# Will this change to a Trainium2 kernel pass its check?

The kernel runs 3 model parts in a row (sdxl, openelm, qwen317) on the 8 cores of one Trainium2 chip. It is written with Tile and Bass and kept as a source tree under src/, which a build step joins into one file. The check builds it, runs it in the instruction-level simulator with the race detector on, and compares the outputs with a reference. The source before the change passes.

## The change

~~~diff
--- a/src/common/exchange.py
+++ b/src/common/exchange.py
@@ -20,9 +20,10 @@
             assert self.k.arena.regions[name].last >= self.k.arena.now, f"{name} is gone, its packets may not be"
             self.sent[local] = self.cc.wait_inc(local, inc, acquire_for_writing=[src], block_collective=True)
             self.waits.append(self.sent[local].ins)
-    def gates(self):
+    def gates(self, early=False):
         waits, self.arrivals = self.arrivals, []
-        return [self.sent.get(local, arrival) for local, arrival in waits], [arrival for _, arrival in waits]
+        sent = [self.sent.get(local, arrival) for local, arrival in waits]
+        return sent, sent if early else [arrival for _, arrival in waits]
     def close(self):
         self.settle()
         assert not self.local, f"{len(self.local)} sends less than planned"
--- a/src/common/stream.py
+++ b/src/common/stream.py
@@ -4,7 +4,7 @@
         return [(out, src)]
     return [(out[:, m], src[:, m]) for m in range(src.shape[1])]
 class Stream:
-    def __init__(self, k, loads, depth=8):
+    def __init__(self, k, loads, depth=12):
         self.k, self.todo, self.count, self.gates, self.small = k, list(loads), 0, [], []
         self.sections = []
         self.sems = [k.tc.alloc_semaphore(f"stream{n}") for n in range(depth)]
--- a/src/openelm/qkv.py
+++ b/src/openelm/qkv.py
@@ -40,6 +40,7 @@
     nc.scalar.activation(k.tile("o_small")[:, 7:8], k.minus_half[:], ACT.Exp)
     nc.vector.tensor_reduce(out=k.tile("o_qk_small")[:, 0:3], in_=sq[:, 0:3, :], axis=X, op=ALU.add)
     rotate(k, ps, slice(0, 3))
+    k.exchange.settle()
     k.filler.take(2)
     pq = k.bank("tr", [P, 3, P], BF16)
     for h in range(3):
--- a/src/qwen317/ffn.py
+++ b/src/qwen317/ffn.py
@@ -21,6 +21,7 @@
         down = lambda c, mt, n=n: downs[6 * n + mt][:, 512 * c : 512 * c + 512]
         parts.append((part, ([part[:, c, :] for c in range(2)], lambda mt: hid[:, mt, :], down, len(cfg.MTS), 512)))
     pipeline.ups(k, "mm", [k.whole("q_hT_all"), hid, *tiles("up"), *downs], first, TURNS, parts, 2)
+    k.nc.gpsimd.tensor_copy(k.tile("q_loaded")[0:1, :], hT[0:1, 0, 0:1])
     k.nc.gpsimd.tensor_copy(k.tile("q_loaded")[0:1, :], downs[-1][0:1, 0:1])
     loaded()
     for n, name in enumerate(("q_part_all", "q_part_all:1")):
--- a/src/schedule.py
+++ b/src/schedule.py
@@ -20,7 +20,7 @@
 from src.sdxl import config as cfg
 from src.sdxl.plan import REGIONS, USES
 LOADS = [
-    "s_wk", "s_wv", "s_wq", "s_mem", "s_wckv", "s_wo",
+    "s_wk", "s_wv", "s_wq", "s_wo", "s_mem", "s_wckv",
     *[f"s_w{n}{j}{part}" for n in ("cq", "co") for part in range(2) for j in range(2)],
     *[f"s_w{n}{j}" for n in ("gate", "up", "down") for j in range(2)],
     "o_wq0", "o_wq1", "o_wkv", "o_wo0", "o_wo1", "o_wo2", *[f"o_w{n}{c}" for n in ("gate", "up", "down") for c in range(2)],
@@ -29,8 +29,8 @@
 def at(k, stage):
     k.arena.now = AT[stage]
     k.stream.pump()
-def resume(k, stage):
-    k.stream.gate(k.exchange.gates())
+def resume(k, stage, early=False):
+    k.stream.gate(k.exchange.gates(early))
     at(k, stage)
 def sdxl(k):
     load.columns(k)
@@ -99,7 +99,7 @@
     o_qkv.run(k)
     at(k, "o_kv")
     o_qkv.share_kv(k)
-    resume(k, "o_attn")
+    resume(k, "o_attn", early=True)
     o_attn.attend(k)
     at(k, "o_wo")
     o_attn.project(k)
@@ -122,7 +122,7 @@
     at(k, "q_in")
     q_inputs.run(k, y1)
     k.exchange.settle()
-    k.stream.gate(k.exchange.gates())
+    k.stream.gate(k.exchange.gates(early=True))
     k.filler.drain()
     o_ffn.send_parts(k, 1)
 def qwen(k):
--- a/src/sdxl/plan.py
+++ b/src/sdxl/plan.py
@@ -34,7 +34,7 @@
     *[region(f"s_w{n}", [10, 320], BF16, "start", "s_qkv") for n in "qkv"],
     region("s_mem", [2048], BF16, "start", "s_ckv"),
     region("s_wckv", [2, 16, 160], BF16, "start", "s_ckv"),
-    region("s_wo", [3, 1280], BF16, "start", "s_attn", "s_attn"),
+    region("s_wo", [3, 1280], BF16, "start", "s_attn"),
     *[region(f"s_wcq{j}{part}", [2 + part, 1280], BF16, "start", "s_cq", ("s_attn", "s_oproj")[j * part]) for j in range(2) for part in range(2)],
     *[region(f"s_wco{j}{part}", [2 + part, 1280], BF16, "s_attn", "s_co", "s_oproj") for j in range(2) for part in range(2)],
     *[region(f"s_w{n}{j}", [5, 640], BF16, "s_oproj", "o_wo") for n in ("gate", "up") for j in range(2)],
~~~

## Review

The diff adds an early argument to Exchange.gates, which swaps arrival waits for sent waits in the second list it returns. This read opens src/common/exchange.py, named by the first hunk, to ask who sets sent, what arrivals holds, and what settle waits for.

~~~text
$ cat -n src/common/exchange.py | sed -n '1,60p'
1	from concourse import mybir
2	from concourse.replica_groups import get_cc_xor_peer_info
3	from src.common.core import CORES
4	GROUPS = [list(range(CORES))]
5	PIECES = {"s_op_all": 2, "s_part_all1": 2, "s_part_all0": 2, "q_part_all": 2}
6	class Exchange:
7	    def __init__(self, k):
8	        self.k, self.block, self.cc, self.sems, self.flying, self.sent, self.arrivals = k, None, None, {}, [], {}, []
9	        self.waits = []
10	    def open(self, sends):
11	        uses = self.k.arena.uses.values()
12	        names = [f"{u.name}:{n}" if n else u.name for u in uses for n in range(PIECES.get(u.name, 1))]
13	        tiles = [self.k.tile(n) for n in dict.fromkeys(u.buffer for u in uses)]
14	        self.block = self.k.tc.collective(replica_groups=GROUPS, shared_outs=[t[:] for t in tiles], sems=len(names) + sends)
15	        self.cc = self.block.__enter__()
16	        self.sems, self.local = dict(zip(names, self.cc.sems)), list(self.cc.sems[len(names) :])
17	    def settle(self, count=None):
18	        now, self.flying = (self.flying, []) if count is None else (self.flying[:count], self.flying[count:])
19	        for name, local, inc, src in now:
20	            assert self.k.arena.regions[name].last >= self.k.arena.now, f"{name} is gone, its packets may not be"
21	            self.sent[local] = self.cc.wait_inc(local, inc, acquire_for_writing=[src], block_collective=True)
22	            self.waits.append(self.sent[local].ins)
23	    def gates(self):
24	        waits, self.arrivals = self.arrivals, []
25	        return [self.sent.get(local, arrival) for local, arrival in waits], [arrival for _, arrival in waits]
26	    def close(self):
27	        self.settle()
28	        assert not self.local, f"{len(self.local)} sends less than planned"
29	        self.block.__exit__(None, None, None)
30	    def _broadcast(self, name, src, dst, critical, **form):
31	        dst, local = self.k.tile(name)[:] if dst is None else dst, self.local.pop()
32	        inc = self.cc.remote_dma_broadcast_einops(dst, src, remote_sem=self.sems[name], local_sem=local, **form)
33	        self._announce(name, inc, local, self.k.nc.gpsimd.remote_dma_broadcast_local_sem_inc, src, dst, critical)
34	    def _announce(self, name, inc, local, local_inc, src, dst, critical=True):
35	        source = next(n for n, t in self.k.tiles.items() if t.tensor.name == src.tensor.name)
36	        self.flying.append((source, local, local_inc, src))
37	        arrival = self.cc.wait_inc(self.sems[name], inc, acquire=[dst])
38	        self.waits.append(arrival.ins)
39	        if critical:
40	            self.arrivals.append((local, arrival))
41	    def gather(self, name, src, pattern, dst=None, critical=True):
42	        self._broadcast(name, src, dst, critical, repeat=pattern)
43	    def scatter(self, name, src, pattern, dst=None, critical=True):
44	        self._broadcast(name, src, dst, critical, rearrange=pattern)
45	    def swap(self, name, src):
46	        dst, sem, local = self.k.tile(name)[:], self.sems[name], self.local.pop()
47	        for arm in self.k.tc.SwitchCoreId([mybir.EngineType.Pool], n=128):
48	            peer = get_cc_xor_peer_info(arm.logical, 1)
49	            engines = bin(peer.peer_dma_mask).count("1")
50	            self.cc.remote_dma(dst, src, remote_sem=sem, local_sem=local, pid=peer.peer_pid, routing_id=peer.peer_routing_id, dma_engine_mask=peer.peer_dma_mask)
51	        self._announce(name, engines, local, engines, src, dst)
52	    def to_first(self, name, src):
53	        dst, sem = self.k.tile(name)[0 : src.shape[0]], self.sems[name]
54	        for arm in self.k.tc.SwitchCoreId([mybir.EngineType.Pool], n=128):
55	            rank = arm.logical % CORES
56	            if rank:
57	                peer = get_cc_xor_peer_info(arm.logical, rank)
58	                self.cc.remote_dma(dst[:, rank, :], src, remote_sem=sem, pid=peer.peer_pid, routing_id=peer.peer_routing_id, dma_engine_mask=peer.peer_dma_mask)
59	            else:
60	                peers = [get_cc_xor_peer_info(arm.logical + r, r) for r in range(1, CORES)]
~~~

Lines 17 to 25 answer it: settle at 21 fills sent, _announce at 40 appends arrivals, and gates falls back to the arrival where a local is not yet settled. The Stream class in src/common/stream.py, from the second hunk, is next: what do the two lists passed to Stream.gate guard, and how are the depth semaphores used?

~~~text
$ cat -n src/common/stream.py | sed -n '1,70p'
1	from src.common.order import after
2	def by_block(out, src):
3	    if len(src.shape) < 3 or src.ap[1][0] == src.shape[-1]:
4	        return [(out, src)]
5	    return [(out[:, m], src[:, m]) for m in range(src.shape[1])]
6	class Stream:
7	    def __init__(self, k, loads, depth=8):
8	        self.k, self.todo, self.count, self.gates, self.small = k, list(loads), 0, [], []
9	        self.sections = []
10	        self.sems = [k.tc.alloc_semaphore(f"stream{n}") for n in range(depth)]
11	    def gate(self, gates):
12	        self.gates = gates
13	    def start(self, small=3):
14	        k, (name, parts) = self.k, self.todo.pop(0)
15	        tile, sem = k.tile(name), self.sems[self.count % len(self.sems)]
16	        self.count += 1
17	        pieces = [piece for part, src in parts for piece in by_block(part(tile), src)]
18	        with k.tc.tile_critical(name=f"load_{name}", done={(sem, 16 * len(pieces)): [tile]}) as section:
19	            for part, src in pieces:
20	                k.nc.sync.dma_start(out=part, in_=src).then_inc(sem, 16)
21	        self.sections = [*self.sections[1 - len(self.sems) :], section]
22	        for inst in self.gates[0] if self.gates else ():
23	            after(k.tc, section, inst.ins, "the stream pauses for an exchange")
24	        self.gates = self.gates[-1:]
25	        for _ in range(min(small, len(self.small))):
26	            self.small.pop(0)()
27	    def flush(self):
28	        while self.small:
29	            self.small.pop(0)()
30	    def pump(self, until=None):
31	        k = self.k
32	        while self.todo and k.arena.regions[self.todo[0][0]].load <= k.arena.now:
33	            name = self.todo[0][0]
34	            self.start()
35	            if name == until:
36	                break
~~~

Lines 22 to 24 answer it: the first load waits on the first list and later loads on the last list, and semaphores rotate by count at line 15. Line 21 keeps as many sections as the depth. Where are sections, gates, settle, resume and semaphore allocations used across src, and where does after come from?

~~~text
$ grep -rnE '\.sections|gates\(|\.gate\(|settle\(|resume\(|alloc_semaphore|def after|def loaded|exchange\.waits|Stream\(|\.pump\(|\.open\(' src
src/sdxl/selfattn.py:71:    k.exchange.settle()
src/sdxl/ffn.py:21:    k.exchange.settle()
src/sdxl/ffn.py:41:    k.exchange.settle()
src/qwen317/ffn.py:16:    pipeline.gates(k, "mm", [k.whole("q_hT_all"), *tiles("gate")], first, TURNS)
src/schedule.py:31:    k.stream.pump()
src/schedule.py:32:def resume(k, stage):
src/schedule.py:33:    k.stream.gate(k.exchange.gates())
src/schedule.py:42:    k.exchange.open(sends=19)
src/schedule.py:48:    k.stream.pump(until="s_wq")
src/schedule.py:63:    k.exchange.settle(2)
src/schedule.py:65:    resume(k, "s_oproj")
src/schedule.py:67:    k.exchange.settle()
src/schedule.py:76:    resume(k, "s_ffn1")
src/schedule.py:85:    resume(k, "s_red1")
src/schedule.py:94:    k.stream.pump()
src/schedule.py:102:    resume(k, "o_attn")
src/schedule.py:109:    k.exchange.settle(2)
src/schedule.py:111:    resume(k, "o_ffn0")
src/schedule.py:113:    k.exchange.settle(3)
src/schedule.py:114:    k.stream.gate(k.exchange.gates())
src/schedule.py:124:    k.exchange.settle()
src/schedule.py:125:    k.stream.gate(k.exchange.gates())
src/schedule.py:140:    o_ffn.store(k, 1, "sa", behind=[*k.exchange.waits, *k.stream.sections])
src/schedule.py:149:        k.stream = Stream(k, [(name, loads[name]) for name in LOADS])
src/common/stream.py:9:        self.sections = []
src/common/stream.py:10:        self.sems = [k.tc.alloc_semaphore(f"stream{n}") for n in range(depth)]
src/common/stream.py:21:        self.sections = [*self.sections[1 - len(self.sems) :], section]
src/common/order.py:21:def after(tc, later, earlier, reason):
src/common/exchange.py:17:    def settle(self, count=None):
src/common/exchange.py:23:    def gates(self):
src/common/exchange.py:27:        self.settle()
src/common/pipeline.py:5:        self.pe, self.act, self.dve = (k.tc.alloc_semaphore(f"pipeline_{n}") for n in ("pe", "act", "dve"))
src/common/pipeline.py:103:def gates(k, group, reads, first, turns):
src/openelm/attn.py:51:    k.exchange.settle()
~~~

The grep shows sections used at src/schedule.py:140, settle(2) at 63 and 109, settle(3) at 113, and a settle at src/openelm/attn.py:51. Since the diff adds a settle and moves loads, src/schedule.py is read: which load order and stages result?

~~~text
$ cat -n src/schedule.py | sed -n '20,99p'
20	from src.sdxl import config as cfg
21	from src.sdxl.plan import REGIONS, USES
22	LOADS = [
23	    "s_wk", "s_wv", "s_wq", "s_mem", "s_wckv", "s_wo",
24	    *[f"s_w{n}{j}{part}" for n in ("cq", "co") for part in range(2) for j in range(2)],
25	    *[f"s_w{n}{j}" for n in ("gate", "up", "down") for j in range(2)],
26	    "o_wq0", "o_wq1", "o_wkv", "o_wo0", "o_wo1", "o_wo2", *[f"o_w{n}{c}" for n in ("gate", "up", "down") for c in range(2)],
27	    *[f"q_wgate{j}" for j in range(6)], *[f"q_wup{j}" for j in range(6)], *[f"q_wdown{n}{m}" for n in range(2) for m in range(6)],
28	]
29	def at(k, stage):
30	    k.arena.now = AT[stage]
31	    k.stream.pump()
32	def resume(k, stage):
33	    k.stream.gate(k.exchange.gates())
34	    at(k, stage)
35	def sdxl(k):
36	    load.columns(k)
37	    k.find_index()
38	    load.x_tiles(k)
39	    consts.early(k, cfg.EPS)
40	    qkv.prepare(k)
41	    load.pad(k)
42	    k.exchange.open(sends=19)
43	    consts.moves(k)
44	    consts.sums(k)
45	    small = vectors.load(k) + load.own_rows(k)
46	    k.later = o_load.rope_inputs(k) + o_load.mask_inputs(k) + o_load.gains(k)
47	    k.nc.gpsimd.tensor_copy(k.tile("s_cols32")[:], k.tile("s_cols")[:])
48	    k.stream.pump(until="s_wq")
49	    k.stream.small = small
50	    k.arena.set_banks(tr=(0, 1, 6, 7), warm=(5,))
51	    at(k, "s_ln1")
52	    k.stream.flush()
53	    warm(k, 20)
54	    ln1.run(k)
55	    at(k, "s_qkv")
56	    k.arena.set_banks(tr=(0, 1), mm=(2, 3, 4, 5), acc=(6, 7), stat=(7,), row=(2, 3, 4, 5), wide_row=(2, 4), warm=(6,))
57	    qkv.run(k)
58	    at(k, "s_attn")
59	    selfattn.attend(k)
60	    k.arena.now = AT["s_ckv"]
61	    ckv.prepare(k)
62	    ckv.project(k)
63	    k.exchange.settle(2)
64	    x1 = oproj.begin(k)
65	    resume(k, "s_oproj")
66	    oproj.self_out(k, x1)
67	    k.exchange.settle()
68	    at(k, "s_cq")
69	    crossattn.queries(k)
70	    at(k, "s_cattn")
71	    crossattn.attend(k)
72	    at(k, "s_co")
73	    oproj.cross_out(k)
74	    at(k, "s_ln3")
75	    ffn.norm_and_gather(k)
76	    resume(k, "s_ffn1")
77	    k.arena.set_banks(tr=(0, 1), mm=(4, 5, 2, 3), wide=(6,), stat=(7,), warm=(7,))
78	    o_load.rope(k)
79	    o_load.mask(k)
80	    q_inputs.place(k)
81	    ffn.keep(k, 0, ffn.begin(k, 0, "mm", more=False))
82	    y1 = ffn.begin(k, 1, "wide")
83	    warm(k, 7)
84	    ffn.critical(k, "mm")
85	    resume(k, "s_red1")
86	    k.arena.set_banks(tr=(0, 1), mm=(2, 3, 6), bg=(4, 5), wide=(6, 3), acc=(7,), stat=(7,), warm=(7,))
87	    k.filler.add(ffn.background(k, 0, "bg"))
88	    k.filler.take(5)
89	    ffn.reduce(k, 1, y1)
90	    ffn.send_out(k, 1)
91	def openelm(k):
92	    k.arena.now = AT["o_in"]
93	    o_load.pad(k)
94	    k.stream.pump()
95	    ffn.store(k, 1)
96	    k.nc.gpsimd.memset(k.tile("o_V")[:, :, :, 64:65], 1.0)
97	    o_inputs.run(k)
98	    at(k, "o_qkv")
99	    o_qkv.run(k)
~~~

The grep of gates and settle showed the two gates that the diff makes early in src/schedule.py at lines 102 and 125. Its second half is read: which stage follows each gate, and what is ordered behind the sections at line 140?

~~~text
$ cat -n src/schedule.py | sed -n '100,165p'
100	    at(k, "o_kv")
101	    o_qkv.share_kv(k)
102	    resume(k, "o_attn")
103	    o_attn.attend(k)
104	    at(k, "o_wo")
105	    o_attn.project(k)
106	    k.filler.drain()
107	    k.nc.gpsimd.memset(k.tile("s_y_all0")[:, 0, 0:1], 0.0)
108	    ffn.send_parts(k, 0)
109	    k.exchange.settle(2)
110	    warm(k, 2)
111	    resume(k, "o_ffn0")
112	    o_ffn.critical(k, 0, "mm")
113	    k.exchange.settle(3)
114	    k.stream.gate(k.exchange.gates())
115	    ffn.reduce(k, 0)
116	    ffn.send_out(k, 0)
117	    k.filler.add(o_ffn.background(k, 1, "bg"))
118	    k.filler.take(4)
119	    y1 = o_ffn.begin(k, 0, "wide")
120	    at(k, "o_red0")
121	    o_ffn.total(k, 0, y1)
122	    at(k, "q_in")
123	    q_inputs.run(k, y1)
124	    k.exchange.settle()
125	    k.stream.gate(k.exchange.gates())
126	    k.filler.drain()
127	    o_ffn.send_parts(k, 1)
128	def qwen(k):
129	    at(k, "q_ffn")
130	    k.arena.set_banks(tr=(0, 1), mm=(2, 3, 6, 7), bg=(4, 5), wide=(0, 1), warm=(4,))
131	    ffn.store(k, 0)
132	    q_ffn.run(k, lambda: None, lambda: k.exchange.to_first("o_y_all0", k.tile("o_y0")[0:64]))
133	    o_ffn.store(k, 0)
134	    y2 = q_ffn.begin(k)
135	    y1 = o_ffn.begin(k, 1, "bg")
136	    o_ffn.total(k, 1, y1)
137	    k.nc.vector.tensor_copy(k.tile("o_y1")[0:64], y1)
138	    warm(k, 12)
139	    k.exchange.to_first("o_y_all1", k.tile("o_y1")[0:64])
140	    o_ffn.store(k, 1, "sa", behind=[*k.exchange.waits, *k.stream.sections])
141	    at(k, "q_out")
142	    q_ffn.finish(k, y2)
143	    q_ffn.store(k)
144	def run_all(tc, ins, outs):
145	    k = Core(tc, ins, outs)
146	    with tc.sbuf_pool(name="arena", bufs=1) as sbuf, tc.psum_pool(name="banks", bufs=1) as psum, tc.manual_schedule():
147	        k.arena = Arena(sbuf, psum, REGIONS + o_plan.REGIONS + q_plan.REGIONS, USES + o_plan.USES + q_plan.USES)
148	        loads = {**load.weights(k), **o_load.weights(k), **q_load.weights(k)}
149	        k.stream = Stream(k, [(name, loads[name]) for name in LOADS])
150	        k.exchange, k.filler, k.sems = Exchange(k), Filler(), Sems(k)
151	        sdxl(k)
152	        openelm(k)
153	        qwen(k)
154	        k.exchange.close()
~~~

The flow shows gates set at lines 102 and 125 of src/schedule.py, with FIFO pumps, and the section list read at 140. Four hazards are named: s_wo bytes, loads passing an arrival, settle counts, and the q_loaded copy. For the first, src/sdxl/plan.py from the last hunk is read: what do the region arguments mean?

~~~text
$ cat -n src/sdxl/plan.py | sed -n '1,75p'
1	from src.common.arena import Region, Use
2	from src.common.core import BF16, F32, P
3	from src.common.stages import AT
4	def region(name, shape, dtype, first, last, load=None):
5	    return Region(name, [P, *shape], dtype, AT[first], AT[last], load and AT[load])
6	def use(name, buffer, shape, first, last, at=0):
7	    return Use(name, buffer, shape, AT[first], AT[last], at)
8	CONSTANTS = [
9	    region("ident", [128], BF16, "start", "end"),
10	    region("zeros", [512], BF16, "start", "end"),
11	    region("minus_half", [1], F32, "start", "end"),
12	    region("ones", [128], BF16, "start", "q_in"),
13	    region("ones32", [128], F32, "start", "s_ln3"),
14	    region("eps_row", [2], F32, "start", "s_ln3"),
15	    region("regroup", [64], BF16, "start", "s_oproj"),
16	    region("by_piece", [128], BF16, "start", "q_in"),
17	    region("vectors_rows", [128], BF16, "start", "s_oproj"),
18	    region("vectors3_rows", [384], BF16, "start", "s_oproj"),
19	    region("vectors5_rows", [640], BF16, "start", "s_oproj"),
20	    region("vectors", [11], F32, "s_oproj", "q_in"),
21	    region("vectors3", [15], F32, "s_oproj", "q_in"),
22	    region("vectors5", [40], F32, "s_oproj", "s_ln3"),
23	    region("bias_rows", [3, 1280], BF16, "start", "q_in"),
24	    region("group_sums", [3, 128], F32, "start", "end"),
25	    region("sums_tmp", [64], F32, "start", "start"),
26	    region("spread", [4, 128], F32, "start", "q_in"),
27	]
28	SMALL = [
29	    region("s_cols", [2, 10], BF16, "start", "s_qkv"),
30	    region("s_cols32", [2, 10], F32, "start", "s_qkv"),
31	    region("s_xown", [1280], BF16, "start", "s_oproj"),
32	]
33	WEIGHTS = [
34	    *[region(f"s_w{n}", [10, 320], BF16, "start", "s_qkv") for n in "qkv"],
35	    region("s_mem", [2048], BF16, "start", "s_ckv"),
36	    region("s_wckv", [2, 16, 160], BF16, "start", "s_ckv"),
37	    region("s_wo", [3, 1280], BF16, "start", "s_attn", "s_attn"),
38	    *[region(f"s_wcq{j}{part}", [2 + part, 1280], BF16, "start", "s_cq", ("s_attn", "s_oproj")[j * part]) for j in range(2) for part in range(2)],
39	    *[region(f"s_wco{j}{part}", [2 + part, 1280], BF16, "s_attn", "s_co", "s_oproj") for j in range(2) for part in range(2)],
40	    *[region(f"s_w{n}{j}", [5, 640], BF16, "s_oproj", "o_wo") for n in ("gate", "up") for j in range(2)],
41	    *[region(f"s_wdown{n}", [3 - n, 1280], BF16, "s_cq", "o_wo", ("s_cq", "s_ffn1")[n]) for n in range(2)],
42	]
43	WORK = [
44	    *[region(f"s_xt{t}", [1280], BF16, "start", "s_ln1") for t in range(2)],
45	    *[region(f"s_xn{t}", [1280], BF16, "s_ln1", "s_ln1") for t in range(2)],
46	    *[region(f"s_ln1_small{t}", [32], F32, "s_ln1", "s_ln1") for t in range(2)],
47	    region("s_hT", [10, 256], BF16, "s_ln1", "s_qkv"),
48	    region("s_QT", [3, 256], BF16, "s_qkv", "s_attn"),
49	    region("s_kv", [1418], BF16, "start", "s_attn"),
50	    *[region(f"s_P{n}", [512], BF16, "s_attn", "s_attn") for n in range(4)],
51	    *[region(f"s_PT{n}", [4, 128], BF16, "s_attn", "s_attn") for n in range(4)],
52	    region("s_nmax", [10], F32, "s_attn", "s_attn"),
53	    region("s_rec", [10], F32, "s_attn", "s_attn"),
54	    region("s_mix", [2, 320], BF16, "s_attn", "s_attn"),
55	    *[region(f"s_mixT{par}", [3, 128], BF16, "s_attn", "s_attn") for par in range(2)],
56	    *[region(f"s_op{par}", [4, 320], BF16, "s_attn", "s_oproj") for par in range(2)],
57	    region("s_own_rows", [2, 2, 128], BF16, "start", "s_oproj"),
58	    region("s_memT", [16, 128], BF16, "s_ckv", "s_ckv"),
59	    region("s_ckv", [2, 160], BF16, "s_ckv", "s_cq"),
60	    *[region(f"s_c{n}", [1280], BF16, "s_cq", "s_cq") for n in "kv"],
61	    region("s_kcT", [10, 128], BF16, "s_cq", "s_cattn"),
62	    region("s_Vc", [20, 65], BF16, "s_cq", "s_cattn"),
63	    *[region(f"s_x{n}", [640], F32, a, b) for n, a, b in ((1, "s_oproj", "s_co"), (2, "s_co", "q_in"))],
64	    region("s_ln2_small", [32], F32, "s_oproj", "s_oproj"),
65	    region("s_h2", [640], BF16, "s_oproj", "s_oproj"),
66	    region("s_h2T", [5, 128], BF16, "s_oproj", "s_cq"),
67	    region("s_qc", [640], BF16, "s_cq", "s_cq"),
68	    region("s_qcT", [5, 128], BF16, "s_cq", "s_cattn"),
69	    region("s_cmax", [10], F32, "s_cattn", "s_cattn"),
70	    region("s_crec", [10], F32, "s_cattn", "s_cattn"),
71	    region("s_Pc", [10, 128], BF16, "s_cattn", "s_cattn"),
72	    region("s_PcT", [10, 128], BF16, "s_cattn", "s_cattn"),
73	    region("s_mixc", [640], BF16, "s_cattn", "s_cattn"),
74	    region("s_mixcT", [5, 128], BF16, "s_cattn", "s_co"),
75	    region("s_ln2_t", [5, 128], F32, "s_oproj", "s_oproj"),
~~~

The plan read covers the declared spans up to line 75, whose placement is still open. The Arena class is built at src/schedule.py:147, so a grep over src/common asks where regions are placed and how the load limit is checked.

~~~text
$ grep -rnE 'class Arena|class Region|def region|def use|\.last|\.first|\.load|offset|capacity|assert|place|def tile|def whole|BYTES' src/common
src/common/arena.py:3:SBUF_BYTES = 191 * 1024
src/common/arena.py:5:BANK_BYTES = 2048
src/common/arena.py:7:class Region:
src/common/arena.py:9:        self.name, self.shape, self.dtype, self.first, self.last, self.offset = name, shape, dtype, first, last, None
src/common/arena.py:10:        self.load = first if load is None else load
src/common/arena.py:16:        return self.first <= other.last and other.first <= self.last
src/common/arena.py:19:        self.name, self.buffer, self.shape, self.first, self.last, self.at, self.size = name, buffer, shape, first, last, at, 1
src/common/arena.py:28:        return self.buffer == other.buffer and not apart and self.first <= other.last and other.first <= self.last
src/common/arena.py:30:def pack(regions, capacity=SBUF_BYTES):
src/common/arena.py:33:            return place(sorted(regions, key=lambda r: -(r.bytes**a) * (r.last - r.first + 1) ** b), capacity)
src/common/arena.py:37:def place(regions, capacity):
src/common/arena.py:38:    placed = []
src/common/arena.py:40:        busy = sorted((o.offset, o.offset + o.bytes) for o in placed if o.meets(r))
src/common/arena.py:46:        if at + r.bytes > capacity:
src/common/arena.py:47:            raise MemoryError(f"no room for {r.name} ({r.bytes} bytes, stages {r.first} to {r.last}) at {at}")
src/common/arena.py:48:        r.offset = at
src/common/arena.py:49:        placed.append(r)
src/common/arena.py:51:class Arena:
src/common/arena.py:57:                assert u is other or not u.meets(other), f"{u.name} and {other.name} meet in {u.buffer}"
src/common/arena.py:60:        assert r.first <= self.now <= r.last, f"{name} is planned for {ORDER[r.first]} to {ORDER[r.last]}, not {ORDER[self.now]}"
src/common/arena.py:61:    def tile(self, name):
src/common/arena.py:63:        return self.sbuf.tile(list(r.shape), r.dtype, name=name, offset=r.offset)
src/common/arena.py:71:        return self.psum.tile(list(shape), dtype, name=f"{group}_{self.serial}", offset=first * BANK_BYTES)
src/common/core.py:13:    def tile(self, name):
src/common/core.py:21:    def whole(self, name):
src/common/stream.py:32:        while self.todo and k.arena.regions[self.todo[0][0]].load <= k.arena.now:
src/common/rows.py:25:def tiles(rows, blocks):
src/common/exchange.py:20:            assert self.k.arena.regions[name].last >= self.k.arena.now, f"{name} is gone, its packets may not be"
src/common/exchange.py:28:        assert not self.local, f"{len(self.local)} sends less than planned"
~~~

src/sdxl/plan.py:37 keeps s_wo live from start to s_attn in both versions, and src/common/arena.py:9-10 and 33 order placement without the load field, so bytes stay put. The q_loaded hunk in src/qwen317/ffn.py is next: what is hT there, and in which order do pipeline.ups and loaded run?

~~~text
$ cat -n src/qwen317/ffn.py | sed -n '1,50p'
1	from src.common import pipeline
2	from src.common.core import ACT, P
3	from src.common.linear import chain
4	from src.qwen317 import config as cfg
5	from src.qwen317.inputs import residual
6	def weight(k, which, n, cols):
7	    j, m = (n % 4, n // 4) if n < 12 else (4, n - 12) if n < 15 else (5, 0)
8	    return k.tile(f"q_w{('gate', 'up')[which]}{j}")[:, m, cols]
9	TURNS = [[0, 4, 8], [1, 5, 9], [2, 6, 10], [3, 7, 11], [12, 13, 14, 15]]
10	def run(k, between, loaded):
11	    hT, hid = k.tile("q_hT_all"), k.tile("q_hid")
12	    rhs = lambda n: hT[:, :, 16 * n : 16 * n + 16]
13	    acts = [k.tile(f"q_act{n}") for n in range(6)]
14	    tiles = lambda name: [k.tile(f"q_w{name}{j}") for j in range(6)]
15	    first = (hid, P, cfg.KT, rhs, lambda i, n, cols: weight(k, i, n, cols), cfg.MTS, ACT.Silu, acts)
16	    pipeline.gates(k, "mm", [k.whole("q_hT_all"), *tiles("gate")], first, TURNS)
17	    between()
18	    parts, downs = [], [k.tile(f"q_wdown{n}{mt}") for n in range(2) for mt in range(6)]
19	    for n in range(2):
20	        part = k.tile(f"q_part{n}")
21	        down = lambda c, mt, n=n: downs[6 * n + mt][:, 512 * c : 512 * c + 512]
22	        parts.append((part, ([part[:, c, :] for c in range(2)], lambda mt: hid[:, mt, :], down, len(cfg.MTS), 512)))
23	    pipeline.ups(k, "mm", [k.whole("q_hT_all"), hid, *tiles("up"), *downs], first, TURNS, parts, 2)
24	    k.nc.gpsimd.tensor_copy(k.tile("q_loaded")[0:1, :], downs[-1][0:1, 0:1])
25	    loaded()
26	    for n, name in enumerate(("q_part_all", "q_part_all:1")):
27	        src = k.tile(f"q_part{n}")[:].rearrange("p c n -> p (c n)").rearrange("p (j n) -> p j n", n=cfg.PIECE)
28	        k.exchange.scatter(name, src, "R (S q) j c -> S (j q) R c", dst=k.tile("q_part_all")[64 * n : 64 * n + 64, :, :])
29	def begin(k):
30	    ps = k.bank("wide", [P, cfg.PIECE])
31	    residual(k, ps)
32	    return ps
33	def finish(k, ps):
34	    nc, got, y = k.nc, k.tile("q_part_all"), k.tile("q_y")
35	    chain(nc, ps[:], ((k.ident[:], got[:, r, :]) for r in range(8)), first=False)
36	    nc.vector.tensor_copy(y[:], ps[:])
37	    k.exchange.to_first("q_y_all", y[:])
38	def store(k):
39	    every, rows = k.tile("q_y_all"), k.outs[2].rearrange("(s q) n -> q s n", s=8)
40	    for j in range(8):
41	        k.store(rows[:, :, j * cfg.PIECE : (j + 1) * cfg.PIECE], every[16 * j : 16 * j + 16, :, :], "sa"[j % 2])
~~~

The lifetimes of the tiles that the qkv settle and the q_loaded copy touch are still open. A grep over src for q_hT, q_loaded and all gather, scatter, swap and to_first calls asks where they live and where the sends are issued.

~~~text
$ grep -rnE 'q_hT|q_loaded|exchange\.(gather|scatter|swap|to_first)|"o_(qT|kv|q|k|hT|kvT)[a-z_0-9]*", "?\[|def (send_parts|send_out|share_kv|critical|attend)' src
src/sdxl/selfattn.py:49:    k.exchange.scatter(name, k.tile(f"s_op{par}")[:], "R (S q) j c -> S (j q) R c", dst=dst)
src/sdxl/selfattn.py:50:def attend(k):
src/sdxl/ckv.py:18:    k.exchange.gather("s_ckv_all", own[:].rearrange("p t c -> p (t c)"), "R p c -> S p R c", dst=k.tile("s_ckv_all")[:].rearrange("p r t c -> p r (t c)"), critical=False)
src/sdxl/crossattn.py:42:def attend(k):
src/sdxl/ffn.py:20:        k.exchange.gather(f"s_h3T_all{name}", own[:].rearrange("p k n -> p (k n)"), "R p c -> S p R c", critical=par == 1)
src/sdxl/ffn.py:35:def critical(k, banks):
src/sdxl/ffn.py:42:def send_parts(k, par):
src/sdxl/ffn.py:45:        k.exchange.scatter(name, k.tile(f"s_part{par}{half}")[:], "R (S q) j c -> S (j q) R c", dst=dst, critical=par == 1)
src/sdxl/ffn.py:63:def send_out(k, par):
src/sdxl/ffn.py:64:    k.exchange.to_first(f"s_y_all{par}", k.tile(f"s_y{par}")[:])
src/sdxl/qkv.py:27:    k.exchange.swap("s_kv_peer", kv[:])
src/qwen317/inputs.py:28:    hT, ps, gain = k.tile("q_hT"), turned(k, [*strides(h, 3), h[:, 0:P]]), column(k, "qwen317_g_m", "vectors3").rearrange("p (m j) -> p m j", j=5)
src/qwen317/inputs.py:34:    k.exchange.gather("q_hT_all", hT[:].rearrange("p n q -> p (n q)"), "R p c -> S p R c")
src/qwen317/plan.py:13:    region("q_hT", [16, 16], BF16, "q_in", "q_ffn"),
src/qwen317/plan.py:17:    region("q_loaded", [1], BF16, "q_ffn", "q_ffn"),
src/qwen317/plan.py:22:    use("q_hT_all", "x_c", [8, 256], "o_ffn0", "q_ffn"),
src/qwen317/ffn.py:11:    hT, hid = k.tile("q_hT_all"), k.tile("q_hid")
src/qwen317/ffn.py:16:    pipeline.gates(k, "mm", [k.whole("q_hT_all"), *tiles("gate")], first, TURNS)
src/qwen317/ffn.py:23:    pipeline.ups(k, "mm", [k.whole("q_hT_all"), hid, *tiles("up"), *downs], first, TURNS, parts, 2)
src/qwen317/ffn.py:24:    k.nc.gpsimd.tensor_copy(k.tile("q_loaded")[0:1, :], downs[-1][0:1, 0:1])
src/qwen317/ffn.py:28:        k.exchange.scatter(name, src, "R (S q) j c -> S (j q) R c", dst=k.tile("q_part_all")[64 * n : 64 * n + 64, :, :])
src/qwen317/ffn.py:37:    k.exchange.to_first("q_y_all", y[:])
src/schedule.py:132:    q_ffn.run(k, lambda: None, lambda: k.exchange.to_first("o_y_all0", k.tile("o_y0")[0:64]))
src/schedule.py:139:    k.exchange.to_first("o_y_all1", k.tile("o_y1")[0:64])
src/openelm/attn.py:7:def attend(k):
src/openelm/attn.py:56:        k.exchange.gather(f"o_h2T_all{half}", hT[:].rearrange("p n q -> p (n q)"), "R p c -> S p R c", critical=half == 0)
src/openelm/plan.py:8:    region("o_qtok", [1], F32, "start", "s_ffn1"),
src/openelm/plan.py:9:    region("o_ktok", [256], F32, "s_ffn1", "s_ffn1"),
src/openelm/plan.py:29:    region("o_qk_small", [16], F32, "o_qkv", "o_kv"),
src/openelm/plan.py:31:    region("o_qkv", [5, 64], BF16, "o_qkv", "o_kv"),
src/openelm/plan.py:33:    region("o_kvT", [128], BF16, "o_kv", "o_wo"),
src/openelm/ffn.py:13:def critical(k, half, banks):
src/openelm/ffn.py:22:def send_parts(k, half):
src/openelm/ffn.py:24:    k.exchange.scatter(f"o_part_all{half}", part[:], "R (S q) j c -> S (j q) R c", dst=k.tile(f"o_part_all{half}")[0:64, :, :], critical=half == 0)
src/openelm/qkv.py:32:def share_kv(k):
src/openelm/qkv.py:37:    k.exchange.gather("o_kvT_all", kvT[:, 0:96], "R p c -> S p R c")
~~~

The settle hunk in src/openelm/qkv.py adds a wait after rotate, and the grep of settle showed the next one at src/openelm/attn.py:51. The read of src/openelm/qkv.py asks what is flying there and what share_kv sends after it.

~~~text
$ cat -n src/openelm/qkv.py | sed -n '20,80p'
20	    nc, s, n = k.nc, k.tile("o_qk_small"), heads.stop - heads.start
21	    qk = ps[:, 64 * heads.start : 64 * heads.stop].rearrange("p (h e) -> p h e", e=64)
22	    xr, t1, t2, out = (k.tile(f"o_{name}")[:, heads, :] for name in ("xr", "t1", "t2", "qkv"))
23	    cos, sin = (k.tile("o_rope")[:, i, heads, :] for i in range(2))
24	    var, rstd = s[:, 4 + heads.start : 4 + heads.stop], s[:, 8 + heads.start : 8 + heads.stop]
25	    nc.vector.tensor_scalar(out=var, in0=s[:, heads], scalar1=1.0 / cfg.DIM, scalar2=cfg.EPS, op0=ALU.mult, op1=ALU.add)
26	    nc.gpsimd.tensor_tensor(out=rstd, in0=var, in1=k.minus_half[:].to_broadcast([P, n]), op=ALU.pow)
27	    nc.vector.tensor_mul(t1, qk, cos)
28	    nc.vector.tensor_mul(t2[:, :, 0:32], qk[:, :, 32:64], sin[:, :, 0:32])
29	    nc.vector.tensor_mul(t2[:, :, 32:64], qk[:, :, 0:32], sin[:, :, 32:64])
30	    nc.vector.tensor_add(xr, t1, t2)
31	    nc.vector.tensor_mul(out, xr, rstd.unsqueeze(2).to_broadcast([P, n, 64]))
32	def share_kv(k):
33	    nc, qkv, kvT = k.nc, k.tile("o_qkv"), k.tile("o_kvT")
34	    pk = k.bank("tr", [P, P], BF16)
35	    nc.tensor.transpose(pk[:], qkv[:, 3:5, :].rearrange("p a e -> p (a e)"), k.ident[:])
36	    nc.vector.tensor_copy(kvT[:], pk[:])
37	    k.exchange.gather("o_kvT_all", kvT[:, 0:96], "R p c -> S p R c")
38	    ps, sq = k.tiles["o_qkv_ps"], k.tile("o_sq")
39	    nc.scalar.activation(sq[:, 0:3, :], ps[:, 0:192].rearrange("p (h e) -> p h e", e=64), ACT.Square)
40	    nc.scalar.activation(k.tile("o_small")[:, 7:8], k.minus_half[:], ACT.Exp)
41	    nc.vector.tensor_reduce(out=k.tile("o_qk_small")[:, 0:3], in_=sq[:, 0:3, :], axis=X, op=ALU.add)
42	    rotate(k, ps, slice(0, 3))
43	    k.filler.take(2)
44	    pq = k.bank("tr", [P, 3, P], BF16)
45	    for h in range(3):
46	        nc.tensor.transpose(pq[:64, h, :], qkv[:, h, :], k.ident[:])
47	    QT = k.tile("o_QT")
48	    nc.scalar.copy(QT[:64, :, :].rearrange("e (u h) n -> e h u n", h=3), pq[:64, :, :].rearrange("e h (u n) -> e h u n", u=4))
49	    k.filler.take(1)
50	def turn_values(k):
51	    nc, vT, V = k.nc, k.tile("o_vT"), k.tile("o_V")
52	    pv = k.bank("tr", [P, 2, 3, 64], BF16)
53	    for kt in range(2):
54	        for u in range(3):
55	            nc.tensor.transpose(pv[:, kt, u, :], vT[64:128, u, kt * P : (kt + 1) * P], k.ident[64:128, 64:128])
56	    nc.scalar.copy(V[:, :, :, 0:64], pv[:])
~~~

src/openelm/qkv.py:37 answers it: the new settle includes the o_kvT_all send of share_kv itself, so its sent wait can replace the arrival. src/qwen317/plan.py:22 puts q_hT_all in shared buffer x_c. Which other uses share each buffer, and at which stages do the o_w and q_w regions load?

~~~text
$ grep -rnE '[ (\[*]use\(|region\(f?"(x_|o_w|q_w|o_kvT|q_part|q_act|q_hid|o_y|q_y)' src
src/sdxl/plan.py:6:def use(name, buffer, shape, first, last, at=0):
src/sdxl/plan.py:92:    use("s_kv_peer", "x_f", [1418], "start", "s_attn"),
src/sdxl/plan.py:93:    use("s_op_all", "x_a", [8, 320], "start", "s_oproj"),
src/sdxl/plan.py:94:    use("s_ckv_all", "x_b", [8, 2, 160], "start", "s_cattn"),
src/sdxl/plan.py:95:    *[use(f"s_h3T_all1{half}", "x_d", [8, 160], "s_oproj", "s_ffn1", 1280 * half) for half in range(2)],
src/sdxl/plan.py:96:    use("s_h3T_all0", "x_c", [8, 320], "s_oproj", "o_wo"),
src/sdxl/plan.py:97:    use("s_part_all1", "x_a", [8, 320], "s_cq", "s_red1"),
src/sdxl/plan.py:98:    use("s_part_all0", "x_b", [8, 320], "s_co", "o_red0"),
src/sdxl/plan.py:99:    use("s_y_all1", "x_f", [8, 320], "s_oproj", "o_attn"),
src/sdxl/plan.py:100:    use("s_y_all0", "x_f", [8, 320], "o_wo", "end"),
src/qwen317/plan.py:6:    region("q_weigh", [2, 64], F32, "start", "q_in"),
src/qwen317/plan.py:8:    *[region(f"q_w{n}{j}", [3 if j < 5 else 1, 768], BF16, START[n][j], "q_ffn", LOAD.get((n, j))) for n in ("gate", "up") for j in range(6)],
src/qwen317/plan.py:9:    *[region(f"q_wdown{n}{m}", [1024], BF16, ("q_in", "q_ffn")[n], "q_ffn", "q_ffn") for n in range(2) for m in range(6)],
src/qwen317/plan.py:15:    *[region(f"q_act{n}", [128], BF16, "q_ffn", "q_ffn") for n in range(6)],
src/qwen317/plan.py:16:    region("q_hid", [6, 128], BF16, "q_ffn", "q_ffn"),
src/qwen317/plan.py:18:    *[region(f"q_part{n}", [2, 512], BF16, "q_ffn", "end") for n in range(2)],
src/qwen317/plan.py:19:    region("q_y", [256], BF16, "q_out", "end"),
src/qwen317/plan.py:22:    use("q_hT_all", "x_c", [8, 256], "o_ffn0", "q_ffn"),
src/qwen317/plan.py:23:    use("q_part_all", "x_a", [8, 256], "q_in", "q_out"),
src/qwen317/plan.py:24:    use("q_y_all", "x_c", [8, 256], "q_out", "end"),
src/openelm/plan.py:16:    *[region(f"o_wq{n}", [2, 3, 768], BF16, "s_ln3", "o_qkv", "s_ffn1") for n in range(2)],
src/openelm/plan.py:17:    region("o_wkv", [2, 4, 3, 192], BF16, "s_ln3", "o_qkv", "s_ffn1"),
src/openelm/plan.py:18:    *[region(f"o_wo{n}", [2, 1536], BF16, ("s_ln3", "s_red1")[n // 2], "o_wo", ("s_ffn1", "s_red1")[n // 2]) for n in range(3)],
src/openelm/plan.py:19:    *[region(f"o_wgate{c}", [2, 3, 448], BF16, "s_red1", "q_ffn") for c in range(2)],
src/openelm/plan.py:20:    *[region(f"o_wup{c}", [2, 3, 448], BF16, "o_kv", "q_ffn", "o_attn") for c in range(2)],
src/openelm/plan.py:21:    *[region(f"o_wdown{n}", [2, 1536], BF16, "o_in", "q_ffn", ("o_attn", "o_ffn0")[n]) for n in range(2)],
src/openelm/plan.py:33:    region("o_kvT", [128], BF16, "o_kv", "o_wo"),
src/openelm/plan.py:49:    region("o_y0", [384], BF16, "o_red0", "q_out"),
src/openelm/plan.py:50:    region("o_y1", [384], BF16, "q_ffn", "end"),
src/openelm/plan.py:54:    use("o_kvT_all", "x_d", [8, 96], "s_red1", "o_attn"),
src/openelm/plan.py:55:    *[use(f"o_h2T_all{half}", "x_e", [8, 192], "s_red1", ("o_ffn0", "q_in")[half], 1536 * half) for half in range(2)],
src/openelm/plan.py:56:    use("o_part_all0", "x_a", [8, 384], "o_in", "o_red0"),
src/openelm/plan.py:57:    use("o_part_all1", "x_d", [8, 384], "o_wo", "q_ffn"),
src/openelm/plan.py:58:    use("o_y_all0", "x_b", [8, 384], "q_in", "end"),
src/openelm/plan.py:59:    use("o_y_all1", "x_e", [8, 384], "q_ffn", "end"),
~~~

The uses show o_y_all0 entering x_b after s_part_all0, so the Pool must see q_hT_all before loaded; the new copy from hT supplies that wait. Open is the rotation of twelve stream semaphores from src/common/stream.py:10: does lib/concourse order a reused done semaphore, and what limit holds on allocation?

~~~text
$ grep -rnE 'def alloc_semaphore|def tile_critical|(out of|not enough|no free|too many|exhaust).*sem|done.*(semaphore|\bsem\b).*(reus|order|previous|earlier|clear|cumul|wait)|(NUM|MAX)_?SEM' lib/concourse
(library or docs, not printed)
~~~

How a reused done semaphore is ordered and what limits the allocation stay open. Does the changed kernel build, and do the outputs match the reference?

## Verdict

1. s_wo: src/sdxl/plan.py:37 keeps first and last; arena.py:33 sorts without load, so bytes stay put. The FIFO pump in stream.py:32 now issues it before s_mem.
2. Settle in share_kv follows the gather at qkv.py:37. Region o_kvT lives to o_wo, so the assert at exchange.py:20 holds for it. attn.py:51 settled later, so older sources likely still live. settle(2) at schedule.py:109 likely still meets the two h2T sends.
3. Early gates: later loads lose the arrival wait (stream.py:22-24). Acquire at exchange.py:37 likely still orders local readers of received tiles.
4. Risk that weighs most: peers send o_y_all0 into x_b of core 0, where s_part_all0 lives until o_red0. Previously the last down load implied arrival of q_hT_all, and the Pool copy of downs[-1] at ffn.py:24 passed that to loaded(). Now the load does not imply it, but the added Pool copy reads hT itself, which is q_hT_all, before loaded(). Its arrival includes core 0, whose gather follows ffn.reduce(k, 0). The same wait precedes the q_part_all scatters into x_a after o_part_all0. Closed, given the acquire.
5. Twelve semaphores: sections at stream.py:21 and schedule.py:140 grow with depth. Ordering of a reused semaphore and the allocation limit were not read; open, but a longer rotation likely lowers reuse risk. The outcome is likely a pass.

Forecast: passes.

## The check

~~~text
tile_stack_sdxl_openelm_qwen317.py: 37 modules, 1687 lines
Relative error of output 0 in the simulator: 5.028e-03
Relative error of output 1 in the simulator: 6.243e-03
Relative error of output 2 in the simulator: 7.350e-03
1 passed
~~~

## What the pass rests on

The change passes with relative errors 5.028e-03, 6.243e-03 and 7.350e-03, which does not name the guard. The heaviest candidate is the Pool copy of hT before loaded() in src/qwen317/ffn.py. Does the check report a race on x_b or x_a once that copy alone is gone?

The added Pool copy reads hT, which is q_hT_all, so the Pool waits for the arrivals from all cores before loaded() sends o_y_all0 into x_b of core 0. The early gate no longer puts that arrival before the last q_wdown load. Without the copy, a core can send while core 0 likely still reads s_part_all0 in x_b, so the race detector should report a data race on x_b. The q_part_all scatters into x_a read q_part0 and q_part1, which are computed from q_hT_all, so they keep their tie to that arrival.

~~~diff
--- a/src/qwen317/ffn.py
+++ b/src/qwen317/ffn.py
@@ -21,7 +21,6 @@
         down = lambda c, mt, n=n: downs[6 * n + mt][:, 512 * c : 512 * c + 512]
         parts.append((part, ([part[:, c, :] for c in range(2)], lambda mt: hid[:, mt, :], down, len(cfg.MTS), 512)))
     pipeline.ups(k, "mm", [k.whole("q_hT_all"), hid, *tiles("up"), *downs], first, TURNS, parts, 2)
-    k.nc.gpsimd.tensor_copy(k.tile("q_loaded")[0:1, :], hT[0:1, 0, 0:1])
     k.nc.gpsimd.tensor_copy(k.tile("q_loaded")[0:1, :], downs[-1][0:1, 0:1])
     loaded()
     for n, name in enumerate(("q_part_all", "q_part_all:1")):
~~~

The check should report a data race, RaceCondition, between the remote write of o_y_all0 into x_b and core 0's reads of s_part_all0, or likewise for q_part_all in x_a.

~~~text
tile_stack_sdxl_openelm_qwen317.py: 37 modules, 1686 lines
E   concourse.bass_interp.WorkerRaceCondition: Worker process crashed during simulation: 1 (exit code 1)
E   Worker 1 raised bass_rust.RaceCondition: Multi-core race on x_b_142: prior op issued by core 0, current op issued by core 1 (detected on core 0)
E   WRITE(x_b_142) without proper synchronization with prior op READ(x_b_142) which is core 0 PE instruction #2067, but this WRITE is only synchronized with core 0 PE instructions through #2061.
E   Prior Instruction I-2643 :  PE Matmult out=[dt.float32@wide_149_2640_set:[[320, 128], [1, 320]]] in=[dt.bfloat16@x_b_142_set+640:[[3072, 128], [1, 320]], dt.bfloat16@by_piece_133_set:[[128, 128], [1, 128]]] start_tensor_calc=False stop_tensor_calc=False tile_size=(128, 128) tile_position=(0, 0) ldweights=False  layer=timed_kernel
E   Current Instruction I-3374 :  PL RemoteDMAHostgenTriggerAnt wait:S[monotonic_255]>=R[Pool_monotonic_255_cnt] out=[dt.bfloat16@x_b_142_set+384:[[3072, 64], [1, 384]]] in=[dt.bfloat16@o_y0_2873_set:[[384, 64], [1, 384]]] local_sem_update=SyncUpdate(sync_type='semaphore', id=183, ant_name='DMAHOSTGEN3_88', update_mode='sem-add-imm', update_value=16, update_reg=None) dma_engine_masks=[65535] alu_ops=[0] n_srcs=[1] n_dsts=[1] dst_core_ids=[4] dst_routing_ids=[0] dst_write_sems=[134] dst_write_sem_names=['collective_18_88'] src_core_ids=[256] src_read_sems=[256] src_read_sem_names=['']  layer=timed_kernel
E   Prior READ AP: PhysicalAccessPattern(ap=[[3072, 128], [1, 320]], offset=640, dtype=dt.bfloat16, dynamic_ap_info=None, memref='x_b_142', memsetref='x_b_142_set', shape_register=None, bass_ap=None)
E   Current WRITE AP: PhysicalAccessPattern(ap=[[3072, 64], [1, 384]], offset=384, dtype=dt.bfloat16, dynamic_ap_info=None, memref='x_b_142', memsetref='x_b_142_set', shape_register=None, bass_ap=None)
E   Shadow view of prior READ:538
E   Shadow view of current WRITE:1844
E   Prior Instruction Traceback:
E     File "test_sim_stack_sdxl_openelm_qwen317.py", line 1161, in test_tile_stack_sdxl_openelm_qwen317
E       _rtest()
E     File "test_sim_stack_sdxl_openelm_qwen317.py", line 867, in test_tile_stack_sdxl_openelm_qwen317
E       _ret = tile_stack_sdxl_openelm_qwen317_kernel(tc, ins, outs)
E     File "src/main.py:8, in tile_stack_sdxl_openelm_qwen317_kernel
E       schedule__run_all(tc, ins, outs)
E     File "src/schedule.py:152, in schedule__run_all
E       schedule__openelm(k)
E     File "src/schedule.py:115, in schedule__openelm
E       sdxl_ffn__reduce(k, 0)
E     File "src/sdxl/ffn.py:58, in sdxl_ffn__reduce
E       common_linear__chain(k.nc, ps[:], ((k.by_piece[:], got[:, r, :]) for r in range(8)), first=not begun)
E     File "src/common/linear.py:4, in common_linear__chain
E       made = nc.tensor.matmul(out, lhsT, rhs, start=first and n == 0, stop=n == len(pairs) - 1)
E   Current Instruction Traceback:
E     File "test_sim_stack_sdxl_openelm_qwen317.py", line 1161, in test_tile_stack_sdxl_openelm_qwen317
E       _rtest()
E     File "test_sim_stack_sdxl_openelm_qwen317.py", line 867, in test_tile_stack_sdxl_openelm_qwen317
E       _ret = tile_stack_sdxl_openelm_qwen317_kernel(tc, ins, outs)
E     File "src/main.py:8, in tile_stack_sdxl_openelm_qwen317_kernel
E       schedule__run_all(tc, ins, outs)
E     File "src/schedule.py:153, in schedule__run_all
E       schedule__qwen(k)
E     File "src/schedule.py:132, in schedule__qwen
E       qwen317_ffn__run(k, lambda: None, lambda: k.exchange.to_first("o_y_all0", k.tile("o_y0")[0:64]))
E     File "src/qwen317/ffn.py:25, in qwen317_ffn__run
E       loaded()
E     File "src/schedule.py:132, in <lambda>
E       qwen317_ffn__run(k, lambda: None, lambda: k.exchange.to_first("o_y_all0", k.tile("o_y0")[0:64]))
E     File "src/common/exchange.py:59, in to_first
E       self.cc.remote_dma(dst[:, rank, :], src, remote_sem=sem, pid=peer.peer_pid, routing_id=peer.peer_routing_id, dma_engine_mask=peer.peer_dma_mask)
E     File "concourse/tile.py", line 1128, in remote_dma
1 failed
~~~

## Why

In src/qwen317/ffn.py the added Pool copy reads q_hT_all before loaded() sends o_y_all0 into x_b; core 0's own q_hT_all gather follows its ffn.reduce(k, 0). By src/common/stream.py, the early gate at the end of openelm drops that arrival from the gates on later loads, so the copy of downs[-1] no longer carries it. The kernel passed with the new copy; with it alone removed, core 1's o_y_all0 write raced with core 0's PE read of x_b in that reduce. No run isolates either early gate, the stream depth, the s_wo load or the added settle. In these versions, the o_y_all0 send held where a Pool copy ahead of it depended on the q_hT_all arrival, through a gated load or by reading the tile, and raced where neither tie remained.

Read before the verdict: src/common/exchange.py:1-60, src/common/stream.py:1-70, src/schedule.py:20-99, src/schedule.py:100-165, src/sdxl/plan.py:1-75, src/qwen317/ffn.py:1-50, src/openelm/qkv.py:20-80.
